# Will this change to a Trainium2 kernel pass its check?

The kernel runs 3 model parts in a row (persimmon, moonl, qwen317) on the 8 cores of one Trainium2 chip. It is written with Tile and Bass and kept as a source tree under src/, which a build step joins into one file. The check builds it, runs it in the instruction-level simulator with the race detector on, and compares the outputs with a reference. The source before the change passes.

## The change

~~~diff
--- a/src/persimmon/attention.py
+++ b/src/persimmon/attention.py
@@ -45,9 +45,9 @@
                 nc.vector.reciprocal(inverse[:, n : n + 1], one[:, 1:2])
                 nc.vector.scalar_tensor_tensor(rows[:, n, :], out[:, n, :], inverse[:, n : n + 1], plan.b_v[:, h + n, :], ALU.mult, ALU.add)
         return divide
-    def send_next():
+    def send_next(ring):
         i, h, rows = mixed.pop(0)
-        out = ps_m.next([P, P], BF)
+        out = ring.next([P, P], BF)
         turn.blocks(ctx, out[:].unsqueeze(1), rows[:].rearrange("p n d -> p (n d)"), 0, 1)
         return lambda on: evac.copy(ctx, plan.send[:, :, h // 2, i, :], out[:].rearrange("p (s j) -> p s j", j=16), on=on)
     with ctx.tc.manual_schedule(engines=ENGINES | {mybir.EngineType.Pool}):
@@ -59,9 +59,10 @@
             for h in range(c.MY_HEADS):
                 n, p, one = 128 * (i + 1), ctx.tile("p", [P, c.TOKENS], BF), ctx.tile("one", [P, 4], F32)
                 s = scores(ctx, plan, i, h, one_bank if n <= 512 else two_banks)
-                send = send_next() if mixed and not project else None
+                ready = bool(mixed) and not project
                 divide = mix_next() if not project and len(turned_p) > 1 else None
                 keep, on_dve = turn_next(ps_t if project else ps_t2) if len(waiting) >= BEHIND else None, not project and h % 2
+                send = send_next(ps_v) if ready else None
                 if keep and not on_dve:
                     keep("act")
                 waiting.append((i, h, p, one))
@@ -101,7 +102,7 @@
                     turned[project.i] = turns.pool_turn(nc.gpsimd)
                     project.keep_v()
                 if project and mixed:
-                    send_next()("act")
+                    send_next(ps_t)("act")
                 if project and len(turned_p) > 1:
                     mix_next()()
                 if not project and (i, h) != (c.TILES - 2, 2):
@@ -110,8 +111,8 @@
         for on in ("act", "dve"):
             turn_next(ps_t2)(on)
             if mixed:
-                send_next()("dve")
+                send_next(ps_v)("dve")
             mix_next()()
-        send_next()("dve")
+        send_next(ps_v)("dve")
         begin_next()
 
~~~

## Review

The change moves the transposes of the mixed rows from ps_m to ps_v or ps_t and moves send_next after turn_next. This read is to find out how attention.py defines its PSUM rings, its lists and the order of the steps.

~~~text
$ cat -n src/persimmon/attention.py | sed -n '1,80p'
1	from concourse import mybir
2	from src.common import evac, softmax, turn, warm
3	from src.common.arena import Banks
4	from src.common.types import ALU, BF, CORES, ENGINES, F32, P
5	from src.persimmon import config as c
6	from src.persimmon import heads, ln1, oproj, qkv, start
7	BEHIND, AHEAD = 2, 2
8	def scores(ctx, plan, i, h, ring):
9	    nc, n = ctx.nc, 128 * (i + 1)
10	    s = ring.next([P, max(n, 512)], F32)
11	    for a in range(0, n, 512):
12	        b = min(a + 512, n)
13	        nc.tensor.matmul(s[:, a:b], plan.qT[:, h, 128 * i : 128 * i + 128], plan.kT[:, h // 2, a:b], start=True, stop=b < n)
14	    nc.tensor.matmul(s[:, n - 128 : n], ctx.const.ident[:], ctx.const.mask[:], start=False, stop=True)
15	    return s
16	def turn_p(ctx, i, p, ps_t):
17	    ps, pT = ps_t.next([P, c.TILES, P], BF), ctx.tile("pT", [P, c.TILES, P], BF)
18	    turn.blocks(ctx, ps, p, 0, i + 1)
19	    return pT, lambda on: evac.copy(ctx, pT[:, : i + 1, :], ps[:, : i + 1, :], on=on)
20	def run(ctx, plan, late, begin_next):
21	    nc = ctx.nc
22	    plan.qT, plan.kT = ctx.tile("qT", [P, c.MY_HEADS, c.TOKENS], BF), ctx.tile("kT", [P, c.PAIRS, c.TOKENS], BF)
23	    nc.vector.memset(plan.qT[:], 0.0)
24	    plan.v = ctx.tile("v", [P, c.TILES, c.MY_COLS], BF)
25	    plan.send = ctx.tile("mix_out", [P, CORES, c.PAIRS, c.TILES, 16], BF)
26	    plan.h = ctx.tile("h", [P, c.KT, c.TOKENS], BF)
27	    ps_qk, ps_v, ps_t, ps_m = (Banks(ctx, name, [bank]) for name, bank in (("qk", 0), ("v", 1), ("turn", 6), ("mix", 7)))
28	    ps_t2 = Banks(ctx, "turn", [0, 6])
29	    one_bank, two_banks, ps_ln = Banks(ctx, "s", [2, 3, 4]), Banks(ctx, "s2", [2, 4]), Banks(ctx, "ln1", [5])
30	    waiting, turned_p, mixed = [], [], []
31	    def turn_next(ring):
32	        i, h, p, one = waiting.pop(0)
33	        pT, keep = turn_p(ctx, i, p, ring)
34	        turned_p.append((i, h, pT, one))
35	        return keep
36	    def mix_next():
37	        (i, h, *first), (_, _, *second) = turned_p.pop(0), turned_p.pop(0)
38	        out, inverse, rows = ps_m.next([P, 2, c.HEAD], F32), ctx.tile("inverse", [P, 2], F32), ctx.tile("mixed", [P, 2, c.HEAD], BF)
39	        for n, (pT, _) in enumerate((first, second)):
40	            for k in range(i + 1):
41	                nc.tensor.matmul(out[:, n, :], pT[:, k, :], plan.v[:, k, 64 * (h + n) : 64 * (h + n) + 64], start=k == 0, stop=k == i)
42	        mixed.append((i, h, rows))
43	        def divide():
44	            for n, (_, one) in enumerate((first, second)):
45	                nc.vector.reciprocal(inverse[:, n : n + 1], one[:, 1:2])
46	                nc.vector.scalar_tensor_tensor(rows[:, n, :], out[:, n, :], inverse[:, n : n + 1], plan.b_v[:, h + n, :], ALU.mult, ALU.add)
47	        return divide
48	    def send_next():
49	        i, h, rows = mixed.pop(0)
50	        out = ps_m.next([P, P], BF)
51	        turn.blocks(ctx, out[:].unsqueeze(1), rows[:].rearrange("p n d -> p (n d)"), 0, 1)
52	        return lambda on: evac.copy(ctx, plan.send[:, :, h // 2, i, :], out[:].rearrange("p (s j) -> p s j", j=16), on=on)
53	    with ctx.tc.manual_schedule(engines=ENGINES | {mybir.EngineType.Pool}):
54	        turned = start.run(ctx, plan)
55	        for i in range(c.TILES):
56	            project = qkv.Project(ctx, plan, i + AHEAD, ps_qk, ps_v) if i + AHEAD < c.TILES else None
57	            stats = ln1.Moments(ctx, plan, i + AHEAD + 1) if i + AHEAD + 1 < c.TILES else None
58	            turns = heads.Turn(ctx, plan, project) if project else None
59	            for h in range(c.MY_HEADS):
60	                n, p, one = 128 * (i + 1), ctx.tile("p", [P, c.TOKENS], BF), ctx.tile("one", [P, 4], F32)
61	                s = scores(ctx, plan, i, h, one_bank if n <= 512 else two_banks)
62	                send = send_next() if mixed and not project else None
63	                divide = mix_next() if not project and len(turned_p) > 1 else None
64	                keep, on_dve = turn_next(ps_t if project else ps_t2) if len(waiting) >= BEHIND else None, not project and h % 2
65	                if keep and not on_dve:
66	                    keep("act")
67	                waiting.append((i, h, p, one))
68	                softmax.top(ctx, s[:, :n], one)
69	                if send:
70	                    send("dve")
71	                if divide:
72	                    divide()
73	                if keep and on_dve:
74	                    keep("dve")
75	                if stats and h < 2:
76	                    stats.take(2 * h, 2 * h + 2)
77	                elif stats and h == 2:
78	                    normed = ln1.rows(ctx, plan, i + AHEAD + 1, moments)
79	                elif project and h == 3:
80	                    turns.dve_norm()
~~~

The lines up to 80 show ps_v on bank 1, ps_t on bank 6, ps_m on bank 7 and ps_t2 on banks 0 and 6; mix_next appends to mixed before divide writes rows. This read is to find out the rest of the loop and the tail.

~~~text
$ cat -n src/persimmon/attention.py | sed -n '80,130p'
80	                    turns.dve_norm()
81	                elif i == c.TILES - 3 and h == 0:
82	                    minus = oproj.shift(ctx, plan)
83	                    late()
84	                softmax.exp(ctx, p[:, :n], s[:, :n], one)
85	                if project:
86	                    if h == 2:
87	                        turns.act_square()
88	                    project.quarter(h)
89	                if h == 2:
90	                    if project:
91	                        turns.dve_sum()
92	                    if i + 1 < c.TILES:
93	                        qkv.transpose(ctx, plan, i + 1, turned[i + 1], ps_m if project else ps_v)
94	                if stats and h == 1:
95	                    moments = stats.root()
96	                if stats and h > 1:
97	                    ln1.transpose(ctx, plan, i + AHEAD + 1, normed, h - 2, ps_ln, "act")
98	                if project and h == 2:
99	                    turns.act_root()
100	                if project and h == 3:
101	                    turned[project.i] = turns.pool_turn(nc.gpsimd)
102	                    project.keep_v()
103	                if project and mixed:
104	                    send_next()("act")
105	                if project and len(turned_p) > 1:
106	                    mix_next()()
107	                if not project and (i, h) != (c.TILES - 2, 2):
108	                    warm.pe(ctx, 1, plan.w_o[0][:, 0, :], 1)
109	        oproj.unit(ctx, plan, minus, 1)
110	        for on in ("act", "dve"):
111	            turn_next(ps_t2)(on)
112	            if mixed:
113	                send_next()("dve")
114	            mix_next()()
115	        send_next()("dve")
116	        begin_next()
~~~

The lines up to 80 show rings made by Banks from src.common.arena, with names such as turn and mix. This read is to find out how a ring gives out a bank and what releases or waits for the earlier owner.

~~~text
$ cat -n src/common/arena.py | sed -n '1,80p'
1	from contextlib import ExitStack
2	from src.common.places import PLACES, SBUF_KB
3	KB = 1024
4	BANK = 2 * KB
5	SIZE = {"bfloat16": 2, "float32": 4}
6	class Arena:
7	    def __init__(self, tc):
8	        self.stack, self.count, self.turns = ExitStack(), 0, {}
9	        self.sb = self.stack.enter_context(tc.sbuf_pool(name="arena", bufs=1))
10	        self.ps = self.stack.enter_context(tc.psum_pool(name="banks", bufs=1))
11	    def _tag(self, name):
12	        self.count += 1
13	        return f"{name}_{self.count}"
14	    def tile(self, name, shape, dtype):
15	        size, *slots = PLACES[name]
16	        turn = self.turns[name] = self.turns.get(name, -1) + 1
17	        offset, need = int(slots[turn % len(slots)] * KB), SIZE[dtype.name]
18	        for n in shape[1:]:
19	            need *= n
20	        assert need <= size * KB and offset + need <= SBUF_KB * KB and offset % 32 == 0, (name, need, size, offset)
21	        return self.sb.tile(shape, dtype, name=name, tag=self._tag(name), offset=offset)
22	    def bank(self, name, shape, dtype, bank):
23	        return self.ps.tile(shape, dtype, name=name, tag=self._tag(name), offset=bank * BANK)
24	    def close(self):
25	        self.stack.close()
26	class Banks:
27	    def __init__(self, ctx, name, banks):
28	        self.mem, self.name, self.banks, self.turn = ctx.mem, name, list(banks), 0
29	    def next(self, shape, dtype):
30	        bank = self.banks[self.turn % len(self.banks)]
31	        self.turn += 1
32	        return self.mem.bank(self.name, shape, dtype, bank)
~~~

The lines answer how a ring works: arena.py line 30 takes a bank by turn and line 23 places a tile there, without a wait of its own. One hazard: in a step without a project, mix_next is now written ahead of send_next, so if one step held both, new rows would be allocated before the older rows are read. How many slots has mixed?

~~~text
$ grep -rnE '"(mixed|inverse|pT|one|p|mix_out|v|h|rows|stats)":|SBUF_KB|PLACES' src/common/places.py
1:SBUF_KB = 207.5
10:    "stats": (160 / 1024, *((2144 + 160 * i) / 1024 for i in range(4))),
11:    "rows": _const(4000, 4096),
12:    "b_up_row": _const(4000, 2048), "gb": _const(6048, 1024), "products": (0.5, 7072 / 1024, 7584 / 1024), "products_next": _const(12192, 512), "b_v": (1, W + 127.125), "mixed": (0.25, W + 126.5, W + 126.75), "inverse": (1 / 32, W + 127, W + 127 + 1 / 32), "kind": _const(1984, 128), "rank": _const(2112, 32),
25:    "h": (24, A), "b_qkv": (1.5, A + 59.5), "bias": (1.5, W + 124.5), "moments": (1 / 32, 1568 / 1024, 1600 / 1024, 2784 / 1024, 2816 / 1024), "b_col": (1, A + 57),
27:    "qT": (6, A + 24), "kT": (3, A + 30), "v": (3, A + 33), "sq": (2, A + 36), "qn": (2, A + 38, A + 40), "turned": (1, A + 42, A + 43),
28:    "tmp": (2, A + 44), "p": (1.5, A + 47, A + 48.5, A + 50), "pT": (1.5, A + 51.5, A + 53, A + 54.5),
29:    "one": (1 / 32, *(A + 56 + i / 32 for i in range(15))), "mix_out": (3, A + 56.5), "mix_in": (3, A + 59.5),
61:PLACES = CONST | PERSIMMON | MOONL | QWEN
~~~

The lines give mixed two SBUF slots (places.py line 12). attention.py shows qkv.Project holding ps_v (line 56) and qkv.transpose taking a ring (line 93). Further hazard: bank 1 shared by sends with these two. This read is to find out when project.v is last read.

~~~text
$ cat -n src/persimmon/qkv.py | sed -n '1,60p'
1	from src.common import evac, turn
2	from src.common.types import BF, F32, P
3	from src.persimmon import config as c
4	PARTS = ((0, 2), (2, 3))
5	def raw(plan, part, k):
6	    step = c.KT // len(plan.w_in[part])
7	    return plan.w_in[part][k // step][:, :, k % step, :]
8	def scale(ctx, plan, part, blocks, on):
9	    lo, hi = PARTS[part]
10	    for k in blocks:
11	        evac.copy(ctx, plan.w_qkv[:, lo:hi, k, :], raw(plan, part, k), ctx.const.col("persimmon_g_a", k), on=on)
12	class Bias:
13	    def __init__(self, ctx, plan, part, bank):
14	        self.ctx, self.plan, self.part, (self.lo, self.hi) = ctx, plan, part, PARTS[part]
15	        self.ps = ctx.mem.bank("bias", [P, self.hi - self.lo, c.MY_COLS], F32, bank)
16	    def blocks(self, blocks):
17	        for k in blocks:
18	            g = k % 4
19	            self.ctx.nc.tensor.matmul(self.ps[32 * g : 32 * g + 32], self.plan.b_col[:, k, :], raw(self.plan, self.part, k),
20	                                      start=k < 4, stop=g > 0 and k >= c.KT - 4)
21	    def finish(self, on):
22	        cols = slice(self.lo, self.hi)
23	        self.ctx.nc.tensor.matmul(self.ps[0:32], self.ctx.const.ident[0:1, 0:32], self.plan.b_qkv[:, cols], start=False, stop=True)
24	        evac.copy(self.ctx, self.plan.bias[:, cols, :], self.ps[:], on=on)
25	def spread_v_bias(ctx, plan, bank):
26	    ps, plan.b_v = ctx.mem.bank("b_v", [P, c.MY_HEADS, c.HEAD], F32, bank), ctx.tile("b_v", [P, c.MY_HEADS, c.HEAD], F32)
27	    ctx.nc.tensor.matmul(ps[:], ctx.const.ones[:], plan.bias[:, 2, :], start=True, stop=True)
28	    evac.copy(ctx, plan.b_v[:], ps[:], on="act")
29	class Project:
30	    def __init__(self, ctx, plan, i, ps_qk, ps_v):
31	        self.ctx, self.plan, self.i = ctx, plan, i
32	        self.qk, self.v = ps_qk.next([P, 2, c.MY_COLS], F32), ps_v.next([P, 1, c.MY_COLS], F32)
33	    def blocks(self, part, blocks):
34	        (lo, hi), tokens = PARTS[part], slice(128 * self.i, 128 * self.i + 128)
35	        for k in blocks:
36	            self.ctx.nc.tensor.matmul((self.qk, self.v)[part][:], self.plan.h[:, k, tokens], self.plan.w_qkv[:, lo:hi, k, :],
37	                                      start=k == 0, stop=part == 1 and k == c.KT - 1)
38	    def bias(self):
39	        self.ctx.nc.tensor.matmul(self.qk[:], self.ctx.const.ones[:], self.plan.bias[:, 0:2, :], start=False, stop=True)
40	    def quarter(self, n):
41	        self.blocks(n // 2, range(8 * (n % 2), 8 * (n % 2) + 8))
42	        if n == 1:
43	            self.bias()
44	    def keep_v(self):
45	        evac.copy(self.ctx, self.plan.v[:, self.i, :], self.v[:, 0, :], on="act")
46	def transpose(ctx, plan, i, rows, ps_t):
47	    ps, cols = ps_t.next([P, 4, P], BF), slice(128 * i, 128 * i + 128)
48	    turn.blocks(ctx, ps, rows, 0, 4)
49	    evac.copy(ctx, plan.kT[:, :, cols], ps[:, 2:4, :], on="act")
50	    for par, on in enumerate(("act", "dve")):
51	        half = slice(64 * par, 64 * par + 64)
52	        evac.copy(ctx, plan.qT[half, par::2, cols], ps[half, 0:2, :], on=on)
~~~

The lines give keep_v on act (qkv.py line 45). Hazard: oproj.unit at attention.py line 109 or oproj.shift at line 82 may hold bank 1. This read is to find out which banks and when.

~~~text
$ cat -n src/persimmon/oproj.py | sed -n '1,60p'
1	from src.common import exchange
2	from src.common.arena import Banks
3	from src.common.types import AX, BF, CORES, F32, P
4	from src.persimmon import config as c
5	PARTS = ((0, 4), (4, 8), (8, 12), (12, 14), (14, c.KT))
6	BANKS = (0, 2, 3, 6, 7)
7	def shift(ctx, plan):
8	    nc, n = ctx.nc, c.MY_TOKENS
9	    plan.shift, minus = ctx.tile("shift", [n, 2], F32), ctx.tile("minus_mean", [n, n + 2], BF)
10	    nc.vector.reduce_sum(plan.shift[:, 0:1], plan.x[:n, :], axis=AX.X)
11	    nc.vector.tensor_copy(minus[:, :n], ctx.const.ident[:n, :n])
12	    nc.vector.memset(minus[:, n : n + 1], 0.0)
13	    nc.vector.tensor_scalar_mul(minus[:, n + 1 :], plan.shift[:, 0:1], -1.0 / c.WIDTH)
14	    nc.vector.tensor_scalar_mul(plan.shift[:, 1:2], minus[:, n + 1 :], -1.0)
15	    return minus
16	def unit(ctx, plan, minus, bank):
17	    nc, n, turned = ctx.nc, c.MY_TOKENS, ctx.mem.bank("unit", [c.MY_TOKENS + 2, c.MY_TOKENS], F32, bank)
18	    nc.tensor.matmul(turned[:], minus[:], ctx.const.ident[:n, :n], start=True, stop=True)
19	    plan.unit = ctx.tile("unit", [n + 2, n], BF)
20	    nc.vector.tensor_copy(plan.unit[:], turned[:])
21	    nc.vector.memset(plan.unit[n : n + 1, :], 1.0)
22	def begin(ctx, plan):
23	    ring, plan.x1_ps = Banks(ctx, "x1T", BANKS), []
24	    for lo, hi in PARTS:
25	        y = ring.next([P, hi - lo, c.MY_TOKENS], F32)
26	        plan.x1_ps.append(y)
27	        for m in range(lo, hi):
28	            ctx.nc.tensor.matmul(y[:, m - lo, :], plan.x[:, 128 * m : 128 * m + 128], plan.unit[:], start=m == lo, stop=False)
29	def receive(ctx, plan):
30	    plan.mix = ctx.tile("mix_in", [P, CORES, c.PAIRS * c.MY_TOKENS], BF)
31	    exchange.scatter(ctx, "mix", plan.mix[:], plan.send[:].rearrange("p s a i j -> p s (a i j)"))
32	    ctx.const.picks(ctx, ctx.trigger)
33	def bank(ctx, plan, b):
34	    n, (lo, hi) = c.MY_TOKENS, PARTS[b]
35	    for m in range(lo, hi):
36	        cols = slice(128 * (m % 4), 128 * (m % 4) + 128)
37	        for k in range(c.KT):
38	            mix = plan.mix[:, k // c.PAIRS, (k % c.PAIRS) * n : (k % c.PAIRS) * n + n]
39	            last = m == hi - 1 and k == c.KT - 1
40	            ctx.nc.tensor.matmul(plan.x1_ps[b][:, m - lo, :], plan.w_o[m // 4][:, k, cols], mix, start=False, stop=last)
~~~

The lines give oproj.unit on bank 1. attention.py line 108 calls warm.pe. Hazard: its scratch bank might be bank 1. Does warm write bank 1 at line 108, and with which flags?

~~~text
$ cat -n src/common/warm.py | sed -n '1,20p'
1	from src.common.arena import Banks
2	from src.common.types import F32, P
3	BANK = 7
4	def pe(ctx, count, values, bank=BANK):
5	    ps = Banks(ctx, "warm", [bank]).next([P, 512], F32)
6	    for _ in range(count):
7	        ctx.nc.tensor.matmul(ps[:], ctx.const.ident[:], values, start=True, stop=True)
~~~

warm.py lines 5 to 7 fill all 2 KB of bank 1 without a reader. The source lines do not show how Tile orders a new tile over an older one at the same offset. This search is to find out which pages of docs speak of manual scheduling, tile release and overlap at explicit offsets.

~~~text
$ grep -rnE 'manual_schedule|offset=|release|overlap' docs
(library or docs, not printed)
~~~

Docs search points to docs/trainium-docs/programming-models/02-tile.md line 48. When does a first write at an overlapping offset wait, and what counts as an error?

~~~text
$ cat -n docs/trainium-docs/programming-models/02-tile.md | sed -n '20,80p'
(library or docs, not printed)
~~~

02-tile.md line 48 gives the wait of a first write for earlier tiles' last use. attention.py loops over c.TILES and c.MY_HEADS, whose values no line has shown. This search is to find out these numbers, so that the steps in which sends and mixes fall can be listed exactly.

~~~text
$ grep -rnE = src/persimmon/config.py
2:TOKENS, WIDTH, HEADS, HEAD, HIDDEN = 768, 2048, 32, 64, 8192
3:ROT = 16
4:EPS = 1e-5
5:SCALE = 0.125
6:TILES = TOKENS // 128
7:KT = WIDTH // 128
8:MY_HEADS = HEADS // CORES
9:PAIRS = MY_HEADS // 2
10:MY_COLS = MY_HEADS * HEAD
11:MY_TOKENS = TILES * OWN
12:MY_HIDDEN = HIDDEN // CORES
13:HT = MY_HIDDEN // 128
14:EIGHT = ("core_a", "core_b", "hbm")
15:SHARDS = {
~~~

config.py gives TILES 6 and HEADS 32, over 8 cores likely MY_HEADS 4. attention.py line 53 opens tc.manual_schedule: where do docs describe manual_schedule?

~~~text
$ grep -rnE manual_schedule docs
(library or docs, not printed)
~~~

The docs search points to 02-tile.md line 184 on manual schedules. Which queue orders and waits does the region keep, and what blocks it?

~~~text
$ cat -n docs/trainium-docs/programming-models/02-tile.md | sed -n '178,215p'
(library or docs, not printed)
~~~

02-tile.md lines 184 to 208 show written order per listed engine, data waits added by Tile, and a deadlock where a slot is freed only later on the same engine. On 8 cores, 32 // 8 is 4 heads. Does the changed kernel pass?

## Verdict

1. The change moves the send transposes from bank 7 to bank 6 in project steps and bank 1 afterwards. In the loop's steps without a project it also puts turn_next and mix_next before send_next.
2. Tile makes a first write wait for the last use of earlier tiles on its bytes. If that last use is written later on the same engine, and the engine is held to written order, neither can go first.
3. Bank 1: with TILES 6, projects run at i 0 to 3, and keep_v (line 102) ends the last one. Sends fall at i=4 h=0 and h=3, i=5 h=1 and h=3. Each copy (line 70) precedes warm (108). qkv.transpose falls at i=4 h=2, where no send runs, and finishes its copies within the step. unit (109) copies before the tail sends. begin_next (116) comes after the last copy.
4. Bank 6: keep("act") (66) precedes the send, whose act copy (104) precedes the next turn_next.
5. Weightiest: a mix before the send could reuse rows. Mixes and sends alternate: turned_p gains one per step from the third step on, and a mix takes two. mixed has two slots, and pop(0) takes the old pair.
6. Queues: PE turn then send; DVE send, keep. Each waits only for instructions written earlier. The region orders ENGINES and Pool (line 53).
7. plan.send is written at line 52, with the same ranges, and read by oproj.receive. No hazard stays open.

Forecast: passes.

## The check

~~~text
tile_stack_persimmon_moonl_qwen317.py: 46 modules, 1989 lines
Relative error of output 0 in the simulator: 3.794e-03
Relative error of output 1 in the simulator: 5.183e-03
Relative error of output 2 in the simulator: 5.485e-03
1 passed
~~~

## What the pass rests on

The run passed with relative errors of 3.794e-03, 5.183e-03 and 5.485e-03. The project step uses ps_t, while bank 1 then holds project.v between quarter(2) and keep_v. Does the safety rest on that choice of bank?

In project steps the send goes to ps_t on bank 6, which keep("act") has already emptied. With ps_v it goes to bank 1. At i=1 h=2 project.quarter(2) has begun to fill project.v there, and quarter(3) and keep_v follow only at h=3. The send's transpose must wait for the last use of project.v, but that use needs quarter(3), written later on PE. PE is held to written order, so the build should find a cycle.

~~~diff
--- a/src/persimmon/attention.py
+++ b/src/persimmon/attention.py
@@ -102,7 +102,7 @@
                     turned[project.i] = turns.pool_turn(nc.gpsimd)
                     project.keep_v()
                 if project and mixed:
-                    send_next(ps_t)("act")
+                    send_next(ps_v)("act")
                 if project and len(turned_p) > 1:
                     mix_next()()
                 if not project and (i, h) != (c.TILES - 2, 2):
~~~

The build should stop with "Deadlock detected!" from Tile's scheduler: the send transpose on bank 1 waits for project.v's release, which likely names keep_v or a matmul of quarter(3). The simulator should not start.

~~~text
tile_stack_persimmon_moonl_qwen317.py: 46 modules, 1989 lines
E   concourse.bass_interp.DeadlockException: Deadlock detected!
E   Tile w_up_1100 (needed by I-6599, InstRemoteWaitInc from src/common/stream.py:14) is waiting for a slot of tag 'w_up_213' of pool 'arena' (bufs=1); live tiles on the bytes of that tag's free slots: n1_815, x_178.
E   Tile v_849 (needed by I-850, InstMatmult from src/common/turn.py:9) is waiting for a slot of tag 'v_148' of pool 'banks' (bufs=1); live tiles on the bytes of that tag's free slots: v_742.
E   If tiles on the same bytes must be live at the same time, give one of them other bytes, for example with offset= or a larger ring window.
Core 0 deadlocked waiting for tile slot w_up_1100 (space=SB, bytes=2097152, tag=Some("w_up_213_arena_95")) in I-6599
Core 0 deadlocked waiting for tile slot v_849 (space=PSUM, bytes=262144, tag=Some("v_148_banks_98")) in I-850
(cores stuck: [0]; every core's waits and its program are in check.log)
1 failed
~~~

## Why

In src/persimmon/attention.py, project-step sends now take ps_t on bank 6, where keep("act") (line 66 as listed) is written before them. Bank 1 holds project.v from quarter(2) at h=2 until keep_v at h=3, and quarter(3) is written after the h=2 send. The changed kernel passed. With ps_v in the project step, the build stopped with "Deadlock detected!": v_849, needed by a transpose at turn.py line 9, waited for bytes on which v_742 was live. That bears out the bank choice in project steps. The runs do not isolate the later sends on bank 1, the new order of the calls, or the w_up_1100 wait in the same message. In these runs, project-step sends on a bank apart from project.v held, and project-step sends on project.v's bank failed at the build.

Read before the verdict: src/persimmon/attention.py:1-80, src/persimmon/attention.py:80-130, src/common/arena.py:1-80, src/persimmon/qkv.py:1-60, src/persimmon/oproj.py:1-60, src/common/warm.py:1-20, docs/trainium-docs/programming-models/02-tile.md:20-80, docs/trainium-docs/programming-models/02-tile.md:178-215.
